# Will this change to a Trainium2 kernel pass its check?

The kernel runs 3 model parts in a row (pythia1b, helium, granmoe) on the 8 cores of one Trainium2 chip. It is written with Tile and Bass and kept as a source tree under src/, which a build step joins into one file. The check builds it, runs it in the instruction-level simulator with the race detector on, and compares the outputs with a reference. The source before the change passes.

## The change

~~~diff
--- a/src/helium/body.py
+++ b/src/helium/body.py
@@ -16,6 +16,7 @@
     k.joined, k.gated = [None] * 7, [None] * 7
     k.act.preload_act_table_set("natural_log_exp_and_others")
     filled = gate_up.together(k, (0, 1, 2))
+    k.g0 = filled
     norm.root(k, 1)
     k.act.preload_act_table_set("silu_and_others")
     gate_up.scale(k, 0, filled)
@@ -26,6 +27,8 @@
             halves = [(slice(96 * n, 96 * n + 96), k.a["piece_b"][:, n, :]) for n in range(2)]
             k.pieces_b = to_rows(k, k.a["own_b"], halves, 1, ("dve", "dve"), k.folded_b)
         gate_up.scale(k, f + 2, filled if f == 0 else gate_up.single(k, f + 2))
+        if f == 1:
+            k.g3 = k.now("pe")
     gate_up.join(k, 4)
     gate_up.join(k, 5)
     gate_up.scale(k, 6, gate_up.single(k, 6))
--- a/src/schedule.py
+++ b/src/schedule.py
@@ -31,32 +31,33 @@
         exchange.all_sent(k)
     store.decoded(k)
 def layer_one(k):
-    exchange.beacon(k, "start")
-    exchange.record(k, 0)
-    k.hold(k.act, k.now("sp"))
     for sp_half, act_half in zip(load.prompt(k, 0), load.prompt(k, 1)):
         k.stream.load(k.sp, *sp_half)
         k.stream.load(k.act, *act_half)
     vectors.load_gains(k)
     vectors.load_small(k)
-    prompt.front(k)
-    exchange.beacon(k, "normed", k.normed[1])
-    exchange.record(k, 1)
-    k.stream.feed(load.projections(k) + load.up(k) + load.out(k), k.normed[1])
+    k.stream.feed(load.projections(k) + load.up(k) + load.out(k))
     vectors.load_rest(k)
     k.stream.feed(g_load.projections(k) + g_load.past(k, "k_past", "k_past"))
+    prompt.front(k)
     prompt.projections(k)
     k.stream.feed(h_load.gate(k) + h_load.up_low(k), k.k_filled)
     prompt.attention_and_up(k)
+    exchange.beacon(k, "kfilled", k.k_filled)
     k.hold(k.pool, k.softmax_done)
     project.clear(k)
     second.up_first_half(k)
+    exchange.beacon(k, "up", k.up_done)
+    k.stream.feed(h_load.up_high(k), k.up_done)
+    exchange.record(k, 0, 1)
     second.down_second_half(k)
     second.turn_keys(k)
+    exchange.beacon(k, "keys", k.keys_read)
+    exchange.record(k, 2)
     k.folded_b = [second.gather_half_b(k, lane) for lane in range(2)][-1]
     prepare.repeat_keys(k)
-    rest = h_load.up_high(k) + h_load.down(k) + g_load.past(k, "v_past", "v_stage") + g_load.output(k)
-    k.stream.feed(rest, arrival(k, "y1"), sent(k, "y1"), k.keys_read)
+    rest = h_load.down(k) + g_load.past(k, "v_past", "v_stage") + g_load.output(k)
+    k.rest = rest
     second.down_early(k, range(0, 8, 2))
     h_body.squares(k, 0)
     second.down_early(k, range(8, 16, 2))
@@ -65,6 +66,10 @@
 def layer_two(k):
     h_body.inputs(k)
     h_body.gate_and_up(k)
+    exchange.beacon(k, "g0", k.g0)
+    exchange.beacon(k, "g3", k.g3)
+    exchange.record(k, 3)
+    k.stream.feed(k.rest, arrival(k, "y1"), sent(k, "y1"), k.keys_read)
     exchange.signal(k, "gated", k.gate_up_done)
     prepare.clear_parts(k)
     h_body.down_first(k)
~~~

## Review

The change moves beacons, records and feeds in src/schedule.py and adds k.rest there and k.g0 and k.g3 in src/helium/body.py. Which files make up src/, so that the definitions of exchange, stream and load can be found?

~~~text
$ wc -l src/*
    1 src/NAME
  206 src/build.py
   64 src/common/arena.py
   30 src/common/consts.py
   91 src/common/exchange.py
   34 src/common/fold.py
   35 src/common/kit.py
   16 src/common/norms.py
   71 src/common/order.py
   12 src/common/shapes.py
   22 src/common/store.py
   18 src/common/stream.py
   72 src/common/vectors.py
    5 src/common/warm.py
   79 src/granmoe/attend.py
   38 src/granmoe/body.py
   14 src/granmoe/config.py
   22 src/granmoe/finish.py
   14 src/granmoe/load.py
   37 src/granmoe/plan.py
   64 src/granmoe/prepare.py
   54 src/granmoe/project.py
   50 src/helium/body.py
    5 src/helium/config.py
   23 src/helium/down.py
   12 src/helium/finish.py
   44 src/helium/gate_up.py
   18 src/helium/load.py
   26 src/helium/norm.py
   25 src/helium/plan.py
   23 src/main.py
   50 src/pythia1b/attend.py
    8 src/pythia1b/config.py
   46 src/pythia1b/finish.py
   20 src/pythia1b/load.py
   46 src/pythia1b/mlp.py
   29 src/pythia1b/norm.py
   60 src/pythia1b/plan.py
   39 src/pythia1b/project.py
   60 src/pythia1b/prompt.py
   14 src/pythia1b/rope.py
   46 src/pythia1b/second.py
   27 src/pythia1b/spread.py
   89 src/schedule.py
 1759 total
~~~

The listing shows 44 entries, with src/schedule.py at 89 lines and src/common/exchange.py at 91. What is the exact order of beacons, records, feeds and signals in src/schedule.py before the change?

~~~text
$ cat -n src/schedule.py | sed -n '1,80p'
1	from src.common import consts, exchange, store, vectors
2	from src.common.exchange import arrival, row_transfer, sent
3	from src.granmoe import body as g_body
4	from src.granmoe import finish as g_finish
5	from src.granmoe import load as g_load
6	from src.granmoe import prepare
7	from src.granmoe import project
8	from src.helium import body as h_body
9	from src.helium import load as h_load
10	from src.pythia1b import load, prompt, second
11	def run(k):
12	    with k.open("constants", ends=("pool",)):
13	        consts.emit(k)
14	        prepare.constants(k)
15	    with k.open("stack") as section:
16	        layer_one(k)
17	        layer_two(k)
18	        layer_three(k)
19	        section.finish("x w_v w_q w_k h_a h_m", k.up_done)
20	        section.finish("w_gate h_up_lo h_up_hi", k.gate_up_done)
21	        store.rows_landed(k, section, "rows_b", arrival(k, "part_h1"))
22	        section.finish("rows_early", k.piece_early)
23	        section.finish("rows_h0 rows_h1", *k.pieces_h)
24	    store.prompt_b(k)
25	    for rows, out in (("rows_early", store.prompt_early), ("rows_h0", store.helium_0), ("rows_h1", store.helium_1), ("rows_late", store.prompt_late)):
26	        with k.open(rows) as section:
27	            store.rows_landed(k, section, rows)
28	        out(k)
29	    with k.open("final"):
30	        g_finish.fold(k, 1)
31	        exchange.all_sent(k)
32	    store.decoded(k)
33	def layer_one(k):
34	    exchange.beacon(k, "start")
35	    exchange.record(k, 0)
36	    k.hold(k.act, k.now("sp"))
37	    for sp_half, act_half in zip(load.prompt(k, 0), load.prompt(k, 1)):
38	        k.stream.load(k.sp, *sp_half)
39	        k.stream.load(k.act, *act_half)
40	    vectors.load_gains(k)
41	    vectors.load_small(k)
42	    prompt.front(k)
43	    exchange.beacon(k, "normed", k.normed[1])
44	    exchange.record(k, 1)
45	    k.stream.feed(load.projections(k) + load.up(k) + load.out(k), k.normed[1])
46	    vectors.load_rest(k)
47	    k.stream.feed(g_load.projections(k) + g_load.past(k, "k_past", "k_past"))
48	    prompt.projections(k)
49	    k.stream.feed(h_load.gate(k) + h_load.up_low(k), k.k_filled)
50	    prompt.attention_and_up(k)
51	    k.hold(k.pool, k.softmax_done)
52	    project.clear(k)
53	    second.up_first_half(k)
54	    second.down_second_half(k)
55	    second.turn_keys(k)
56	    k.folded_b = [second.gather_half_b(k, lane) for lane in range(2)][-1]
57	    prepare.repeat_keys(k)
58	    rest = h_load.up_high(k) + h_load.down(k) + g_load.past(k, "v_past", "v_stage") + g_load.output(k)
59	    k.stream.feed(rest, arrival(k, "y1"), sent(k, "y1"), k.keys_read)
60	    second.down_early(k, range(0, 8, 2))
61	    h_body.squares(k, 0)
62	    second.down_early(k, range(8, 16, 2))
63	    second.send_early(k)
64	    h_body.squares(k, 1)
65	def layer_two(k):
66	    h_body.inputs(k)
67	    h_body.gate_and_up(k)
68	    exchange.signal(k, "gated", k.gate_up_done)
69	    prepare.clear_parts(k)
70	    h_body.down_first(k)
71	    gated = arrival(k, "gated")
72	    jobs = [row_transfer(k.a["piece_b"][:, n, :], k.a["rows_b"][:, n]) for n in range(2)]
73	    exchange.to_root(k, [exchange.Job("rows_b", jobs, (*k.pieces_b, gated))])
74	    exchange.gather(k, "x", k.a["send_x"], k.a["recv_x"], k.shared, gated)
75	    h_body.early_rows(k)
76	    g_body.take(h_body.down_lane(k, 0))
77	    h_body.send_lane(k, 0)
78	    exchange.to_root(k, [exchange.Job("rows_early", [row_transfer(k.a["piece_early"], k.a["rows_early"])], (k.piece_early,))])
79	    prepare.sort_values(k)
80	def layer_three(k):
~~~

The listing gave src/common/exchange.py 91 lines, and the change calls its beacon and record with new names and indices. Which semaphores do beacon and signal use?

~~~text
$ cat -n src/common/exchange.py | sed -n '1,80p'
1	from typing import NamedTuple
2	from concourse.libnrt import PhysicalAddress
3	from concourse.replica_groups import get_dma_mask_from_physical, logical_to_physical_core_id
4	from src.common.order import Mark
5	from src.common.shapes import CORES, OWN
6	NODE_CORES, ALL_ENGINES = 128, 16
7	class Port:
8	    def __init__(self, k, name):
9	        self.arrived, self.sent = (k.tc.alloc_semaphore(f"{kind}_{name}") for kind in ("arrived", "sent"))
10	        self.total, self.own = 0, k.pool.remote_dma_broadcast_local_sem_inc
11	def _open(k, name, after):
12	    port = k.ports[name] = Port(k, name)
13	    k.hold(k.pool, *after)
14	    return port
15	def _send(k, name, out, in_, after, **pattern):
16	    port = _open(k, name, after)
17	    inst = k.pool.remote_dma_broadcast_einops(out, in_, port.arrived, port.sent, **pattern)
18	    port.total = inst.ins.remote_sem_inc()
19	class Job(NamedTuple):
20	    name: str
21	    transfers: list
22	    after: tuple
23	    from_root: bool = True
24	def to_root(k, jobs):
25	    ports = [Port(k, job.name) for job in jobs]
26	    for port, job in zip(ports, jobs):
27	        senders = range(0 if job.from_root else 1, CORES)
28	        port.total, port.own = sum(_engines(r) for r in senders) * len(job.transfers), ALL_ENGINES * len(job.transfers)
29	        k.ports[job.name] = port
30	    for arm in k.pool.switch_core_id(n=NODE_CORES):
31	        rank = arm.logical % CORES
32	        root = PhysicalAddress.from_phys(logical_to_physical_core_id(arm.logical - rank))
33	        mask = get_dma_mask_from_physical(arm.pa.phys, root.phys)
34	        assert mask.bit_count() == _engines(rank)
35	        for port, job in zip(ports, jobs):
36	            for mark in job.after:
37	                k.pool.wait_ge(mark.sem, mark.value)
38	            sent = 0
39	            if rank or job.from_root:
40	                for to, source in job.transfers:
41	                    k.pool.remote_dma(to(rank), source, port.arrived, port.sent, root.pnc, root.rid, mask)
42	                    sent += _engines(rank)
43	            if rank:
44	                k.pool.sem_inc(port.arrived, port.total)
45	            if sent < port.own:
46	                k.pool.sem_inc(port.sent, port.own - sent)
47	def all_sent(k):
48	    for name in k.ports:
49	        k.hold(k.pool, sent(k, name))
50	    k.pool.wait_ge(k.beacon_sent, len(k.beacons))
51	def _engines(rank):
52	    return ALL_ENGINES if rank < CORES // 2 else 8
53	def arrival(k, name):
54	    return Mark(k.ports[name].arrived, k.ports[name].total, None)
55	def sent(k, name):
56	    return Mark(k.ports[name].sent, k.ports[name].own, None)
57	def signal(k, name, *after):
58	    port = _open(k, name, after)
59	    inst = k.pool.remote_sem_update_broadcast(port.arrived, port.sent)
60	    port.total = inst.ins.remote_sem_inc()
61	def scatter(k, name, send, recv, *after):
62	    _send(k, name, recv, send, after, rearrange="R p S t -> S p R t")
63	def lane_of(ap, lane):
64	    return ap.rearrange("p (i j) t -> p j i t", j=2)[:, lane]
65	def both_lanes(ap):
66	    return ap.rearrange("p (i j) t -> p i (j t)", j=2)
67	def gather(k, name, mine, every, *after):
68	    _send(k, name, every, mine, after, repeat="R p f -> S p R f")
69	def row_transfer(piece, rows):
70	    return lambda rank: rows[:, rank * OWN : (rank + 1) * OWN], piece
71	def beacon(k, name, *after):
72	    sems = [k.tc.alloc_semaphore(f"beacon_{name}_{r}") for r in range(CORES)]
73	    if not hasattr(k, "beacons"):
74	        k.beacons, k.beacon_sent = [], k.tc.alloc_semaphore("beacon_sent")
75	    k.beacons.append(sems)
76	    for arm in k.pool.switch_core_id(n=NODE_CORES):
77	        rank = arm.logical % CORES
78	        root = PhysicalAddress.from_phys(logical_to_physical_core_id(arm.logical - rank))
79	        mask = get_dma_mask_from_physical(arm.pa.phys, root.phys)
80	        mask &= -mask
~~~

The order before the change and the sending half of exchange.py were shown; beacon allocates eight semaphores per name and runs a switch on k.pool, and record was not shown. What do the last lines of beacon and record emit, and which engines wait?

~~~text
$ cat -n src/common/exchange.py | sed -n '70,91p'
70	    return lambda rank: rows[:, rank * OWN : (rank + 1) * OWN], piece
71	def beacon(k, name, *after):
72	    sems = [k.tc.alloc_semaphore(f"beacon_{name}_{r}") for r in range(CORES)]
73	    if not hasattr(k, "beacons"):
74	        k.beacons, k.beacon_sent = [], k.tc.alloc_semaphore("beacon_sent")
75	    k.beacons.append(sems)
76	    for arm in k.pool.switch_core_id(n=NODE_CORES):
77	        rank = arm.logical % CORES
78	        root = PhysicalAddress.from_phys(logical_to_physical_core_id(arm.logical - rank))
79	        mask = get_dma_mask_from_physical(arm.pa.phys, root.phys)
80	        mask &= -mask
81	        for mark in after:
82	            k.pool.wait_ge(mark.sem, mark.value)
83	        k.pool.remote_sem_update(sems[rank], k.beacon_sent, root.pnc, root.rid, mask)
84	        if rank:
85	            for r in range(CORES):
86	                k.pool.sem_inc(sems[r], 1)
87	def record(k, *which):
88	    for sems in [k.beacons[w] for w in which]:
89	        for r in (4, 0, 1, 5, 2, 6, 3, 7):
90	            k.sp.wait_ge(sems[r], 1)
91	            k.done("sp", k.sp.nop())
~~~

Each arm of beacon waits for its marks on k.pool and then updates the root; record makes k.sp wait for eight semaphores per index it names, each followed by a nop. SP queue order and the Pool waits are hazards. The change moves feed relative to k.normed[1] and k.up_done. On which engines does stream.feed issue loads, and where does it apply its marks?

~~~text
$ cat -n src/common/stream.py | sed -n '1,18p'
1	from src.common.order import Count
2	SLOTS = 8
3	class Stream:
4	    def __init__(self, k):
5	        self.k, self.next = k, 0
6	        self.slots = [Count(k, f"stream_{n}", step=16) for n in range(SLOTS)]
7	    def load(self, queue, name, out, in_, *after):
8	        k, slot = self.k, self.slots[self.next % SLOTS]
9	        self.next += 1
10	        k.hold(queue, *after)
11	        if slot.value:
12	            k.hold(queue, slot.now())
13	        k.loaded[name] = slot.mark(queue.dma_start(out=out, in_=in_))
14	    def marks(self, name):
15	        return [mark for part, mark in self.k.loaded.items() if part.rstrip("0123456789") == name]
16	    def feed(self, loads, *after):
17	        for name, out, in_ in loads:
18	            self.load(self.k.sp, name, out, in_, *after)
~~~

The feed waits for its marks on k.sp before each load, and a load also waits for the previous load in its slot of 8. The stream lines show that the loads write whatever tile the load functions name, so places decide overwrites. The change moves loads of layer one ahead of prompt.front. At which offsets does the plan of pythia1b put the tiles, and which tiles share bytes?

~~~text
$ cat -n src/pythia1b/plan.py | sed -n '1,60p'
1	from src.common.arena import BF16, F32
2	from src.common.shapes import EARLY, HALF, LATE, OWN, P, T, TILES
3	BUFFERS = [
4	    ("x", "w1", 0, (P, 3, 2048), BF16, "front", "front"),
5	    ("w_v", "w1", 12288, (P, 2, 2048), BF16, "front", "qk"),
6	    ("w_q", "w1", 20480, (P, 2, 2048), BF16, "front", "qk"),
7	    ("w_k", "w1", 28672, (P, 2, 2048), BF16, "front", "qk"),
8	    ("h_a", "w1", 36864, (P, TILES, T), BF16, "front", "qk"),
9	    ("h_m", "w1", 49280, (P, TILES, T), BF16, "front", "up"),
10	    ("w_up", "w2", 0, (P, 2, 8192), BF16, "front", "up"),
11	    ("w_o", "w3", 0, (P, 2, 2048), BF16, "front", "decode"),
12	    ("w_down", "w3", 8192, (P, 8, 2048), BF16, "front", "decode"),
13	    ("hid_b", "act", 0, (P, 8, HALF), BF16, "attend", "down_b"),
14	    ("hid_a", "act", 3072, (P, 8, HALF), BF16, "up", "decode"),
15	    ("q_t", "act", 6144, (P, 2, T), BF16, "qk", "attend"),
16	    ("k_t", "act", 7680, (P, 2, T), BF16, "qk", "attend"),
17	    ("trig_raw", "act", 9216, (48, 2, 8, 32), BF16, "front", "front"),
18	    ("junk", "act", 12288, (P, 2048), BF16, "front", "front"),
19	    ("v_r", "act", 13824, (P, 3, OWN), BF16, "qk", "attend"),
20	    ("probs", "act", 11520, (P, 3, T), BF16, "attend", "attend"),
21	    ("probs_t", "act", 9216, (P, 3, T), BF16, "attend", "attend"),
22	    ("mix_t", "act", 15360, (P, 2, T), BF16, "attend", "decode"),
23	    ("rope_tab", "act", 16896, (64, 2, T), BF16, "front", "attend"),
24	    ("rope_tmp", "act", 18432, (64, 2, T), F32, "attend", "attend"),
25	    ("x_own", "act", 66176, (P, 3, OWN), BF16, "front", "decode"),
26	    ("send_b", "act", 21504, (P, TILES, HALF), BF16, "down_b", "down_a"),
27	    ("recv_b0", "act", 27648, (P, 8, HALF), BF16, "front", "down_a"),
28	    ("recv_b1", "act", 30720, (P, 8, HALF), BF16, "front", "down_a"),
29	    ("recv_y0", "act", 6144, (P, 8, HALF), BF16, "down_b", "decode"),
30	    ("recv_y1", "act", 9216, (P, 8, HALF), BF16, "down_b", "decode"),
31	    ("send_early", "w1", 56832, (P, TILES, EARLY), BF16, "down_b", "hdown"),
32	    ("recv_early", "act", 16896, (P, 8, 2 * EARLY), BF16, "down_b", "hdown"),
33	    ("send_late", "w1", 26624, (P, TILES, LATE), BF16, "hdown", "decode"),
34	    ("recv_late", "w1", 42496, (P, 8, 2 * LATE), BF16, "hdown", "decode"),
35	    ("own_b", "const", 4096, (P, 2, HALF), BF16, "down_b", "decode"),
36	    ("own_early", "const", 4864, (P, 2, EARLY), BF16, "hdown", "decode"),
37	    ("own_late", "const", 5376, (P, 2, LATE), BF16, "decode", "decode"),
38	    ("fold_tmp", "act", 12288, (P, 2, 2 * EARLY), F32, "down_b", "decode"),
39	    ("piece_b", "act", 67712, (96, 2, OWN), BF16, "gate_up", "hdown"),
40	    ("piece_early", "w1", 37376, (P, OWN), BF16, "hdown", "decode"),
41	    ("piece_late", "w1", 37888, (LATE, OWN), BF16, "decode", "decode"),
42	    ("rows_b", "w1", 14336, (96, 2, 2048), BF16, "hdown", "final"),
43	    ("rows_early", "w1", 28672, (P, 2048), BF16, "hdown", "final"),
44	    ("rows_late", "w1", 32768, (LATE, 2048), BF16, "hdown", "final"),
45	    ("gains", "const", 0, (P, 88), F32, "front", "final"),
46	    ("rows_ln", "const", 4096, (8, 1024), BF16, "front", "front"),
47	    ("rows_rms", "const", 6144, (12, OWN), BF16, "front", "front"),
48	    ("rows_qk", "const", 352, (2, OWN), BF16, "front", "front"),
49	    ("rows_up", "act", 18432, (1, 1024), BF16, "front", "front"),
50	    ("rows_out", "act", 20480, (3, OWN), BF16, "front", "front"),
51	    ("bias", "const", 928, (P, 20), F32, "front", "final"),
52	    ("stats", "const", 1024, (P, 2, 4, 6), F32, "front", "front"),
53	    ("moments", "const", 1312, (P, 2, 2), F32, "front", "front"),
54	    ("norm_scale", "const", 1344, (P, 3), F32, "front", "front"),
55	    ("act_sums", "const", 1376, (P, 4), F32, "front", "front"),
56	    ("row_max", "const", 1408, (P, 3, 2), F32, "front", "attend"),
57	    ("row_sum", "const", 1440, (P, 3, 2), F32, "front", "attend"),
58	]
59	GAIN_A, BIAS_A, GAIN_M, BIAS_M, GAIN_H, GAIN_G = 0, 16, 32, 48, 64, 80
60	B_Q, B_K, B_V, B_O, B_DOWN, B_UP, B_OUT = 0, 2, 4, 6, 8, 10, 18
~~~

The feeds of h_load write tiles for helium while layer one runs. At which offsets does the plan of helium place h_up_lo, h_up_hi and the other tiles?

~~~text
$ cat -n src/helium/plan.py | sed -n '1,25p'
1	from src.common.arena import BF16, F32
2	from src.common.shapes import HALF, OWN, P, TILES
3	from src.helium.config import HIDDEN
4	BUFFERS = [
5	    ("w_gate", "w1", 0, (P, 8, 2 * HIDDEN), BF16, "attend", "gate_up"),
6	    ("h_up_lo", "w1", 28160, (P, 6, 2 * HIDDEN), BF16, "attend", "gate_up"),
7	    ("h_up_hi", "w1", 49280, (P, 2, 2 * HIDDEN), BF16, "down_b", "gate_up"),
8	    ("h_down", "w2", 0, (P, 7, 2048), BF16, "down_b", "hdown"),
9	    ("h_sq", "act", 21504, (P, 2, 8, HALF), BF16, "gate_up", "gate_up"),
10	    ("h_in0", "act", 27648, (P, 8, HALF), BF16, "gate_up", "gate_up"),
11	    ("h_in1", "act", 30720, (P, 8, HALF), BF16, "gate_up", "gate_up"),
12	    ("h_hid", "act", 0, (P, 7, HALF), BF16, "gate_up", "hdown"),
13	    ("h_root", "act", 14336, (P, HALF), F32, "gate_up", "gate_up"),
14	    ("h_tmp0", "act", 33792, (P, 2, HALF), F32, "gate_up", "gate_up"),
15	    ("h_tmp1", "act", 35328, (P, 2, HALF), F32, "gate_up", "gate_up"),
16	    ("send_h", "act", 21504, (P, TILES, HALF), BF16, "hdown", "decode"),
17	    ("send_x", "const", 5632, (P, 192), BF16, "hdown", "decode"),
18	    ("recv_h0", "act", 27648, (P, 8, HALF), BF16, "hdown", "decode"),
19	    ("recv_h1", "act", 30720, (P, 8, HALF), BF16, "hdown", "decode"),
20	    ("recv_x", "w1", 22528, (P, 8, 192), BF16, "hdown", "decode"),
21	    ("own_h", "act", 14336, (P, 2, HALF), BF16, "decode", "decode"),
22	    ("piece_h", "w1", 25600, (96, 2, OWN), BF16, "decode", "decode"),
23	    ("rows_h0", "w1", 0, (96, 2048), BF16, "hdown", "final"),
24	    ("rows_h1", "w1", 4096, (96, 2048), BF16, "hdown", "final"),
25	]
~~~

The plans show h_up_hi at w1 49280, where h_m lies until up. Hazards: reads of h_m that lost a wait, beacon marks, semaphore number, SP order. The change uses k.up_done and the y1 port earlier or later than before. Where does src/pythia1b/second.py set up_done?

~~~text
$ cat -n src/pythia1b/second.py | sed -n '1,46p'
1	from src.common import exchange
2	from src.common.exchange import arrival, both_lanes, lane_of
3	from src.common.shapes import EARLY, HALF
4	from src.granmoe import prepare
5	from src.pythia1b import finish, mlp
6	RESIDUAL_BANK = 1
7	KEY_BANKS = (0, 2, 3, 4)
8	EARLY_TOKENS, LATE_TOKENS = slice(0, EARLY), slice(EARLY, HALF)
9	def up_first_half(k):
10	    for f, bank in enumerate((4, 5, 1, 6, 7, 0, 2, 3)):
11	        mlp.gelu(k, f, 0, bank, mlp.up(k, f, 0, bank))
12	    k.up_done = k.now("pe")
13	    for _ in prepare.fold_weights(k):
14	        pass
15	    k.weights_folded = k.now("dve")
16	def down_second_half(k):
17	    for lane in range(2):
18	        for i in range(8):
19	            d = 2 * i + lane
20	            mlp.down_tiles(k, [d], 1, slice(0, HALF), 4 + i % 4, k.a["send_b"][:, d : d + 1, :])
21	        exchange.scatter(k, f"part_b{lane}", lane_of(k.a["send_b"], lane), k.a[f"recv_b{lane}"], k.now("act"))
22	        if lane == 0:
23	            k.opened_b = finish.residual(k, "b", RESIDUAL_BANK)
24	def turn_keys(k):
25	    transposed = [prepare.transpose_keys(k, group, bank) for group, bank in enumerate(KEY_BANKS)]
26	    k.hold(k.dve, k.weights_folded)
27	    k.hold(k.act, k.weights_folded)
28	    for group, bank in enumerate(KEY_BANKS):
29	        prepare.keep_keys(k, group, bank, transposed[group], ("dve", "act")[group % 2])
30	    k.keys_made = (k.now("dve"), k.now("act"))
31	def gather_half_b(k, lane):
32	    folded = finish.fold_b(k, lane, RESIDUAL_BANK, k.opened_b)
33	    exchange.gather(k, f"y{lane}", k.a["own_b"][:, lane, :], k.a[f"recv_y{lane}"], folded, arrival(k, f"part_b{lane}"))
34	    return folded
35	def down_early(k, tiles):
36	    for d in tiles:
37	        mlp.down_tiles(k, [d, d + 1], 0, EARLY_TOKENS, (5, 6, 7, 4)[d // 2 % 4], k.a["send_early"][:, d : d + 2, :])
38	def send_early(k):
39	    exchange.scatter(k, "part_early", both_lanes(k.a["send_early"]), k.a["recv_early"], k.now("act"))
40	def down_late(k, banks):
41	    for n, bank in enumerate(banks):
42	        d = 4 * n
43	        yield from mlp.down_steps(k, range(d, d + 4), 0, LATE_TOKENS, bank, k.a["send_late"][:, d : d + 4, :], step=2)
44	def send_late(k, *after):
45	    exchange.scatter(k, "part_late", both_lanes(k.a["send_late"]), k.a["recv_late"], *after)
46	    k.down_done = k.now("pe")
~~~

up_done is the PE count after mlp.up. Where in src/ are beacon, record, beacon_sent and h_m used?

~~~text
$ grep -rnE 'keys_read|beacon|record\(|k\.loaded|stream\.marks|\.feed\(|"(h_m|h_a|x|w_up|h_up_hi|h_down|v_stage|g_wo)"|small\["rest"\]|normed|up_done|is_root' src
src/schedule.py:19:        section.finish("x w_v w_q w_k h_a h_m", k.up_done)
src/schedule.py:20:        section.finish("w_gate h_up_lo h_up_hi", k.gate_up_done)
src/schedule.py:34:    exchange.beacon(k, "start")
src/schedule.py:35:    exchange.record(k, 0)
src/schedule.py:43:    exchange.beacon(k, "normed", k.normed[1])
src/schedule.py:44:    exchange.record(k, 1)
src/schedule.py:45:    k.stream.feed(load.projections(k) + load.up(k) + load.out(k), k.normed[1])
src/schedule.py:47:    k.stream.feed(g_load.projections(k) + g_load.past(k, "k_past", "k_past"))
src/schedule.py:49:    k.stream.feed(h_load.gate(k) + h_load.up_low(k), k.k_filled)
src/schedule.py:58:    rest = h_load.up_high(k) + h_load.down(k) + g_load.past(k, "v_past", "v_stage") + g_load.output(k)
src/schedule.py:59:    k.stream.feed(rest, arrival(k, "y1"), sent(k, "y1"), k.keys_read)
src/schedule.py:68:    exchange.signal(k, "gated", k.gate_up_done)
src/schedule.py:74:    exchange.gather(k, "x", k.a["send_x"], k.a["recv_x"], k.shared, gated)
src/common/stream.py:13:        k.loaded[name] = slot.mark(queue.dma_start(out=out, in_=in_))
src/common/stream.py:15:        return [mark for part, mark in self.k.loaded.items() if part.rstrip("0123456789") == name]
src/common/order.py:34:        k.loaded.clear()
src/common/vectors.py:27:        k.small["rest"].mark(k.sp.dma_start(out=k.a["g_trig"][:, n, :], in_=k.ins["granmoe_" + name].broadcast_to([P, 32])))
src/common/vectors.py:29:    k.is_root = rank < 1
src/common/vectors.py:31:    k.small["rest"].mark(k.sp.dma_start(out=k.a["x_own"], in_=own))
src/common/exchange.py:50:    k.pool.wait_ge(k.beacon_sent, len(k.beacons))
src/common/exchange.py:71:def beacon(k, name, *after):
src/common/exchange.py:72:    sems = [k.tc.alloc_semaphore(f"beacon_{name}_{r}") for r in range(CORES)]
src/common/exchange.py:73:    if not hasattr(k, "beacons"):
src/common/exchange.py:74:        k.beacons, k.beacon_sent = [], k.tc.alloc_semaphore("beacon_sent")
src/common/exchange.py:75:    k.beacons.append(sems)
src/common/exchange.py:83:        k.pool.remote_sem_update(sems[rank], k.beacon_sent, root.pnc, root.rid, mask)
src/common/exchange.py:87:def record(k, *which):
src/common/exchange.py:88:    for sems in [k.beacons[w] for w in which]:
src/common/store.py:9:    k.sp.dma_start(out=out, in_=rows, cond=k.is_root)
src/pythia1b/norm.py:5:    x, root = k.a["x"][:, n, :], k.a["norm_scale"][:, n : n + 1]
src/pythia1b/norm.py:9:    return k.loaded[f"x{n}_0"], k.loaded[f"x{n}_1"]
src/pythia1b/norm.py:11:    x, stats, moments, sums = k.a["x"], k.a["stats"], k.a["moments"], k.a["act_sums"]
src/pythia1b/norm.py:26:    normed0 = scale(k, 0, moments[:, 0, 0:1], ALU.subtract, root0)
src/pythia1b/norm.py:27:    normed2 = scale(k, 2, moments[:, 1, 0:1], ALU.subtract, root2)
src/pythia1b/norm.py:28:    normed1 = scale(k, 1, sums[:, 1:2], ALU.add, root1)
src/pythia1b/norm.py:29:    k.normed = (normed0, normed1, normed2)
src/pythia1b/spread.py:9:    k.hold(k.pe, k.normed[n])
src/pythia1b/spread.py:13:    x = k.a["x"][:, n, :].rearrange("p (i q j) -> p i j q", i=2, j=LANES)
src/pythia1b/spread.py:22:        k.h_a_ready[d] = k.done("dve", k.dve.tensor_scalar(k.a["h_a"][:, d, :], out[:, d % 2, :], gain, bias, ALU.mult, ALU.add))
src/pythia1b/spread.py:26:        k.h_m_ready[d] = k.done("act", k.act.activation(k.a["h_m"][:, d, :], out[:, d % 2, :], ACT.Identity, bias=bias, scale=gain))
(81 lines in all)
~~~

Among the first 40 of 81 lines, the calls of record all stand in src/schedule.py; the other lines were not shown. The feed of h_up_hi, over the bytes of h_m, now has up_done as its only mark. Which lines of src/pythia1b/mlp.py read h_m, w_up or wait for loads?

~~~text
$ grep -rnE 'up_done|k\.loaded|stream\.marks|"(h_m|h_a|w_up|h_up_hi|h_down|x_own|send_early)"|small\["rest"\]|k\.done\("pe"|def ' src/pythia1b/mlp.py
6:def tokens_of(half):
8:def up(k, f, half, bank):
9:    w = by_tile(k.a["w_up"], LANES)
13:        k.hold(k.pe, k.loaded[f"w_up{d // 4}"], k.h_m_ready[d])
15:        last = k.pe.matmul(out, cols, k.a["h_m"][:, d, tokens_of(half)], start=d == 0, stop=d == TILES - 1)
16:    return k.done("pe", last)
17:def gelu(k, f, half, bank, filled):
23:def down(k, d, half, tokens, out, start=True):
30:        k.hold(k.pe, k.loaded[name], ready)
34:def down_steps(k, tiles, half, tokens, bank, send, step):
40:            k.hold(k.act, k.done("pe", last))
44:def down_tiles(k, tiles, half, tokens, bank, send):
~~~

up ends in a PE mark and reads h_m at mlp.py line 15. The change raises the beacons from two to five, eight semaphores each. Where does the library state its semaphore allocator?

~~~text
$ grep -rnE 'def alloc_semaphore|NUM_SEMAPHORES|num_semaphores|[Oo]ut of semaphores|free_semaphores|MAX_SEM|max_sem|semaphore_range' lib/concourse
(library or docs, not printed)
~~~

The library search pointed to alloc_semaphore in tile_rust.pyi line 734. What do the lines around it say on the handles?

~~~text
$ cat -n lib/concourse/tile_rust.pyi | sed -n '715,770p'
(library or docs, not printed)
~~~

By tile_rust.pyi lines 735-737, a semaphore from alloc_semaphore is cleared and given back at the close of its context, or before that by free_semaphores within a critical section. record covers indices 0, 1, 2 and 3, while the appended order kfilled, up, keys, g0, g3 puts g3 at 4, so the g3 beacon is recorded by no line. The rule on clears and the number of ids stay open. Does the check report the unwaited g3 increments?

## Verdict

1. The change drops the start and normed beacons, adds kfilled, up, keys, g0 and g3, feeds early weights without normed[1], loads h_up_hi after up_done, and feeds the rest later.
2. h_up_hi over h_m (w1 49280): mlp.py lines 15-16 read h_m on PE and end in a PE mark; second.py line 12 takes up_done after the last up, and the feed waits for its marks on k.sp before each load. This hazard is closed.
3. The later loads of h_down and v_stage still wait for y1 and keys_read. The SP waits of record follow Pool updates whose marks stand earlier in the program, so a deadlock is unlikely.
4. Beacon indices are kfilled 0, up 1, keys 2, g0 3, g3 4. record(0, 1), record(2) and record(3) leave g3 without a wait at the root. Before, both beacons were recorded on SP.
5. all_sent waits for the sender's own beacon_sent, not for arrival at the root. The closing clear of the g3 semaphores is therefore likely not ordered with the remote increments. This risk weighs most and likely fires as a semaphore race.
6. Still open: the number of semaphore ids and the detector's exact rule.

Forecast: semaphore race.

## The check

~~~text
tile_stack_pythia1b_helium_granmoe.py: 42 modules, 1604 lines
E   concourse.bass_interp.WorkerRaceCondition: Worker process crashed during simulation: 1 (exit code 1)
E   Worker 1 raised bass_rust.SemaphoreRace: Pool (I-13053) clears semaphore 161:beacon_g3_0 from 1 to 0 but is not ordered after these increments of it, which may then land after it:
E     core 0 (I-7287) (incremented it to 1)
1 failed
~~~

## Finding the cause

The answer is yes: the check reports that Pool clears beacon_g3_0 without order after its increment, even core 0's own remote update. The five beacons and the four recorded indices settle the cause. Does a record of index 4, placed after the feed of k.rest, remove this report?

The message names semaphore 161, beacon_g3_0, which Pool clears from 1 to 0 without an order after the increment by core 0. exchange.py lines 72-75 allocate eight semaphores per beacon and append them; line 83 sends each rank's update to the root. The wait for them lies in record, lines 87-91, which names beacons by index. The changed schedule appends kfilled, up, keys, g0 and g3 as 0 to 4, but records 0, 1, 2 and 3. The new line exchange.record(k, 3) in layer_two thus leaves index 4 without a wait at the root. The wait for beacon_sent in all_sent, line 50, did not order the clear after that increment, even for core 0's update to itself.

~~~diff
--- a/src/schedule.py
+++ b/src/schedule.py
@@ -70,6 +70,7 @@
     exchange.beacon(k, "g3", k.g3)
     exchange.record(k, 3)
     k.stream.feed(k.rest, arrival(k, "y1"), sent(k, "y1"), k.keys_read)
+    exchange.record(k, 4)
     exchange.signal(k, "gated", k.gate_up_done)
     prepare.clear_parts(k)
     h_body.down_first(k)
~~~

The kernel likely passes: SP waits for all eight g3 semaphores after it has issued the rest of the loads, so the closing clear follows their increments, and the loads keep their place. The part most open is the number of semaphores, though the build already accepted five beacons.

~~~text
tile_stack_pythia1b_helium_granmoe.py: 42 modules, 1605 lines
Relative error of output 0 in the simulator: 4.123e-03
Relative error of output 1 in the simulator: 4.886e-03
Relative error of output 2 in the simulator: 4.892e-03
1 passed
~~~

## Why

In src/schedule.py the change appends five beacons, kfilled, up, keys, g0 and g3, as indices 0 to 4, but its record calls name 0, 1, 2 and 3. The SP waits that record in src/common/exchange.py emits are therefore missing for g3. The check raised SemaphoreRace on worker 1, which is core 0: Pool clears beacon_g3_0 without being ordered after core 0's increment. Adding the single line exchange.record(k, 4) after the feed of k.rest made the check pass, which bears this out; the runs do not isolate whether that position matters. The wait for beacon_sent in all_sent already stood in the failing version. Here the schedule that left one beacon unrecorded failed, while the source before the change and the version that passed record every beacon they append.

Read before the verdict: src/schedule.py:1-80, src/common/exchange.py:1-80, src/common/exchange.py:70-91, src/common/stream.py:1-18, src/pythia1b/plan.py:1-60, src/helium/plan.py:1-25, src/pythia1b/second.py:1-46, lib/concourse/tile_rust.pyi:715-770.
